# Will this change to a Trainium2 kernel pass its check?

The kernel runs 3 model parts in a row (sana, mpt1b, qwenmoe) on the 8 cores of one Trainium2 chip. It is written with Tile and Bass and kept as a source tree under src/, which a build step joins into one file. The check builds it, runs it in the instruction-level simulator with the race detector on, and compares the outputs with a reference. The source before the change passes.

## The change

~~~diff
--- a/src/common/gains.py
+++ b/src/common/gains.py
@@ -1,17 +1,21 @@
 from src.common.consts import BF, F32, P
 from src.common.ticks import wait
 class Gains:
-    def __init__(self, e, c, shelf, small, vectors):
-        nc, pe, v = e.nc, e.nc.tensor, e.nc.vector
-        n, long = 16 * len(vectors), [name for name, x in vectors if x.shape[0] > 2048]
+    def __init__(self, e, shelf, name, vectors):
+        self.name, self.vectors = name, vectors
+        n = self.n = 16 * len(vectors)
+        long = self.long = [name for name, x in vectors if x.shape[0] > 2048]
         self.col = {name: 16 * i for i, (name, _) in enumerate(vectors)}
         self.tail = {name: n + 2 * i for i, name in enumerate(long)}
-        rows = shelf.put("gain_rows", [n, P], BF, 0, 0)
-        ends = shelf.put("gain_ends", [1, len(long), 192], BF, 0, 0)
-        small.put("gains", [(rows[self.col[m]:self.col[m] + 16, :], x[0:2048].rearrange("(k p) -> k p", p=P)) for m, x in vectors])
-        small.put("gain_ends", [(ends[:, i, :], dict(vectors)[m][2048:2240].unsqueeze(0)) for i, m in enumerate(long)])
-        self.f, self.b = shelf.put("gains_f", [P, P], F32, 0, 5), shelf.put("gains_b", [P, P], BF, 0, 5)
-        small.wait(pe, "gains", "gain_ends")
+        cols = n + 2 * len(long)
+        self.f, self.b = shelf.put(f"{name}_f", [P, cols], F32, 0, 5), shelf.put(f"{name}_b", [P, cols], BF, 0, 5)
+    def load(self, e, rows, ends):
+        self.rows, self.ends = rows, ends
+        e.stream.put(self.name, [(rows[self.col[m]:self.col[m] + 16, :], x[0:2048].rearrange("(k p) -> k p", p=P)) for m, x in self.vectors]
+                     + [(ends[:, i, :], dict(self.vectors)[m][2048:2240].unsqueeze(0)) for i, m in enumerate(self.long)])
+    def turn(self, e, c):
+        pe, v, n, long, rows, ends = e.nc.tensor, e.nc.vector, self.n, self.long, self.rows, self.ends
+        e.stream.wait(pe, self.name)
         wait(pe, (e.dve, c.made))
         main, rest = e.turns.take(pe), e.side.take(pe)
         pe.transpose(main.bf16[:, 0:n], rows[:], c.ident[0:n, 0:n])
--- a/src/common/outputs.py
+++ b/src/common/outputs.py
@@ -1,19 +1,36 @@
-from src.common.consts import BF, P
+from concourse.replica_groups import get_cc_xor_peer_info
 from src.common.ticks import Tick, wait
-class Output:
-    def __init__(self, e, name, rows, cols):
-        self.e, self.buf = e, e.nc.dram_tensor(f"{name}_all", [rows, cols], BF)
+ENGINES = 4
+def few(mask):
+    bits = [i for i in range(16) if mask >> i & 1][:ENGINES]
+    return sum(1 << i for i in bits)
+class Home:
+    def __init__(self, e, name):
+        self.e = e
         self.sent, self.arrive = Tick(e.tc, f"{name}_sent"), Tick(e.tc, f"{name}_here", fresh=True)
-    def send(self, row, rows, parts, ready):
+    def send(self, dst, src, ready):
         g = self.e.nc.gpsimd
         wait(g, *ready)
-        for src, first, n in parts:
-            dst = self.buf[row:row + rows, first:first + n]
-            op = g.remote_dma_broadcast_einops(dst, src, remote_sem=self.arrive.sem, local_sem=self.sent.sem, repeat="R p n -> S p (R n)")
-            self.arrive.n += op.ins.remote_sem_inc()
-            self.sent.n += g.remote_dma_broadcast_local_sem_inc
+        for arm in g.switch_core_id(n=128):
+            r = arm.logical % 8
+            peer = get_cc_xor_peer_info(arm.logical, r)
+            g.remote_dma(dst[:, r], src, self.arrive.sem, self.sent.sem, peer.peer_pid, peer.peer_routing_id, few(peer.peer_dma_mask))
+            if r:
+                g.sem_inc(self.arrive.sem, 8 * ENGINES)
+        self.sent.n += ENGINES
+        self.arrive.n += 8 * ENGINES
     def finish(self):
         wait(self.e.nc.gpsimd, self.arrive.at(), self.sent.at())
-    def store(self, queue, out):
-        queue.dma_start(out=out[:, :], in_=self.buf[:, :])
+class Spread:
+    def __init__(self, e, name):
+        self.e = e
+        self.sent, self.arrive = Tick(e.tc, f"{name}_sent"), Tick(e.tc, f"{name}_here", fresh=True)
+    def send(self, dst, src, ready):
+        g = self.e.nc.gpsimd
+        wait(g, *ready)
+        op = g.remote_dma_broadcast_einops(dst, src, remote_sem=self.arrive.sem, local_sem=self.sent.sem, repeat="R p n -> S p R n")
+        self.arrive.n += op.ins.remote_sem_inc()
+        self.sent.n += g.remote_dma_broadcast_local_sem_inc
+    def finish(self):
+        wait(self.e.nc.gpsimd, self.arrive.at(), self.sent.at())
 
--- a/src/mpt1b/order.py
+++ b/src/mpt1b/order.py
@@ -1,9 +1,9 @@
-from src.common.consts import P
 from src.mpt1b import attend, columns, mlp, prepare, qkv
 from src.qwenmoe import prepare as qprep
 def attention(k, x):
     e, c, m = k.e, k.c, k.m
-    Gm = prepare.make_G(e, m, k.gains, "mpt1b_g_m", [m.G_read])
+    Gm = prepare.make_G(e, m, k.more, "mpt1b_g_m", [m.G_read])
+    load = lambda *pieces: [prepare.load_down(e, m, k.ins, i, k.free_sana if i == 0 else [e.pe.at()]) for i in pieces]
     QK, T, S, X, here, M, C, x2 = {}, {}, {}, {}, {}, {}, {}, {}
     def scored(t):
         T[t] = qkv.turned(e, c, m, t, QK[t])
@@ -14,6 +14,7 @@
     for t in range(3):
         M[t] = columns.merged(e, c, m, t, x[t])
         QK[t] = qkv.queries_keys(e, c, m, t, x[t], k.gw_qkv, M[t], [lambda: scored(t - 1)] if t else [])
+        load(2 * t, 2 * t + 1)
         qkv.values(e, m, t, M[t], [lambda: mixed(t - 1)] if t else [])
     scored(2)
     gw = prepare.fold(e, m, "up", [Gm])
@@ -25,22 +26,25 @@
     mixed(2)
     residual(1, lambda: send(0))
     residual(2, lambda: send(1))
-    qprep.load_values(e, k.q, k.ins, [e.pe.at()])
-    k.keys = [qprep.turn_keys(e, c, k.q, i) for i in range(8)][6:]
+    load(6, 7)
     send(2)
+    k.y0.finish()
     return x2, gw
 def first_tile(k, x2, gw):
-    e, c, m = k.e, k.c, k.m
-    k.M = [columns.merged(e, c, m, 3 + t, x2[t]) for t in range(3)]
+    e, c, m, q = k.e, k.c, k.m, k.q
+    qprep.load_keys(e, q, k.ins, [])
+    qprep.small_loads(e, q, k.ins, [])
+    qprep.load_values(e, q, k.ins, [])
+    k.M = [columns.merged(e, c, m, 3 + t, x2[t]) for t in range(1)]
     k.H = {0: mlp.hidden(e, c, m, 0, x2[0], gw, k.M[0])}
-    for part in k.y0_parts:
-        k.y0.send(*part)
+    e.nc.scalar.preload_act_table_set(k.ROOTS)
+    k.M += [columns.merged(e, c, m, 3 + t, x2[t]) for t in (1, 2)]
     here = mlp.parts(e, m, 0, mlp.turned(e, c, m, 0, k.H[0]))
     k.H[1] = mlp.hidden(e, c, m, 1, x2[1], gw, k.M[1])
-    k.read = [e.pe.at()]
+    k.keys = [qprep.turn_keys(e, c, q, i) for i in range(8)][6:]
     return last(k, 0, here)
 def last(k, t, here):
     y = mlp.summed(k.e, k.c, k.m, t, here)
-    k.y1.send(P * t, P, [(k.m.y1[:, t, :], 0, 2048)], [y])
+    k.y1.send(k.m.y1_all[t][:], k.m.y1[:, t, :], [y])
     return y
 
--- a/src/mpt1b/plan.py
+++ b/src/mpt1b/plan.py
@@ -6,12 +6,13 @@
         a, self.mine = e.arena, mine
         self.w_qkv = a.place("mw_qkv", "M", 0, [P, KT, 3 * COLS], BF, 0, 3)
         self.w_o = a.place("mw_o", "M", 24576, [P, KT, COLS], BF, 0, 3)
-        self.w_up = a.place("mw_up", "D", 0, [P, KT, HIDDEN], BF, 1, 5)
+        self.w_up = a.place("mw_up", "D", 0, [P, KT, HIDDEN], BF, 1, 4)
         self.w_down = a.place("mw_down", "E", 0, [P, HT, D], BF, 3, 5)
         self.xT = [a.place(f"mxT{t}", "XT", 4608 * (5 + t), [P, KT, P], BF, 3, 3) for t in range(TILES)]
-        self.x2T = [a.place(f"mx2T{t}", "XT", 4608 * (5 + t), [P, KT, P], BF, 4, 4 + t // 2) for t in range(TILES)]
+        self.x2T = [a.place(f"mx2T{t}", "XT", 4608 * (5 + t), [P, KT, P], BF, 4, 4) for t in range(TILES)]
         self.mixT = [a.place(f"mmixT{t}", "XT", 4608 * (1 + t), [P, KT, P], BF, 3, 3) for t in range(TILES)]
-        self.got = [a.place(f"mgot{t}", "XT", 4608 * (1 + t), [P, 8, COLS], BF, 4, 5) for t in range(TILES)]
+        self.got = [a.place(f"mgot{t}", "XT", 4608 * (1 + t), [P, 8, COLS], BF, 4, 5 if t else 4) for t in range(TILES)]
+        self.y1_all = [a.place(f"y1_all{t}", "XT", 4608 * i, [P, 8, COLS], BF, 5, 5) for t, i in enumerate((5, 1, 7))]
         self.part = [a.place(f"mpart{i}", "XT", 4608 * 4 * i, [P, D], BF, 4, 5) for i in range(2)]
         s = Shelf(a, "D", 40960)
         self.qkN = [s.put(f"mqkN{i}", [P, 2 * COLS], BF, 3, 3) for i in range(2)]
--- a/src/mpt1b/prepare.py
+++ b/src/mpt1b/prepare.py
@@ -5,10 +5,10 @@
 from src.mpt1b.config import COLS, HIDDEN, HIDE, KT, ROWS, SCALE, T
 def rows_of(dst, w):
     return (dst, w[:, :].rearrange("(k p) n -> p k n", p=P))
-def small_loads(e, m, I, small):
-    here = bass.ds(e.nc.scalar.snap(e.nc.scalar.partition_id() * COLS), COLS)
-    small.put("m_own", [(m.own[:, i, :], I[f"mpt1b_{g}"][here].unsqueeze(0).to_broadcast((P, COLS))) for i, g in enumerate(("g_a", "g_m"))])
-    small.put("m_slope", [(m.slope_bf[:], I["mpt1b_slope"][:].unsqueeze(0).to_broadcast((P, 2)))])
+def small_loads(e, m, I):
+    here = bass.ds(e.nc.sync.snap(e.cuts.pid * COLS), COLS)
+    e.stream.put("m_own", [(m.own[:, i, :], I[f"mpt1b_{g}"][here].unsqueeze(0).to_broadcast((P, COLS))) for i, g in enumerate(("g_a", "g_m"))]
+                 + [(m.slope_bf[:], I["mpt1b_slope"][:].unsqueeze(0).to_broadcast((P, 2)))])
 def load_attention(e, m, I):
     for i, n in enumerate("qkv"):
         e.stream.put(f"m_{n}", [rows_of(m.w_qkv[:, :, COLS * i:COLS * i + COLS], I[f"mpt1b_w_{n}"])])
@@ -26,14 +26,14 @@
     m.md_free, m.up_loads, m.down_loads = [(e.dve, k)] * 3, [], []
     m.xc_free, m.qkN_free, m.hid_free, m.hidT_free, m.part_free = ([none] * 2 for _ in range(5))
     m.p_free, m.pT_free = [none] * 2, [none] * 2
-def alibi(e, m, small, ready):
+def alibi(e, m, ready):
     g, v = e.nc.gpsimd, e.nc.vector
     wait(g, *ready)
     a = e.pool.mark(g.iota(m.gap[:], pattern=[[1, T]], base=-256, channel_multiplier=-1, allow_small_or_imprecise_dtypes=True))
     b = e.pool.mark(g.memset(m.hide[:], 0.0))
     wait(g, (e.pool, b))
     b = e.pool.mark(g.affine_select(out=m.hide[:], in_=m.hide[:], compare_op=ALU.is_ge, fill=HIDE, base=0, pattern=[[-1, P]], channel_multiplier=1))
-    small.wait(v, "m_slope")
+    e.stream.wait(v, "m_own")
     wait(v, (e.pool, b), *ready)
     k = e.dve.mark(v.tensor_scalar(out=m.slope[:, 2:4], in0=m.slope_bf[:], scalar1=1.0 / SCALE, scalar2=None, op0=ALU.mult))
     wait(v, (e.dve, k))
--- a/src/qwenmoe/order.py
+++ b/src/qwenmoe/order.py
@@ -2,8 +2,8 @@
 from src.qwenmoe import attend, rope, tokens
 def attention(k, x):
     e, c, q = k.e, k.c, k.q
-    ready, root = tokens.scaled(e, c, q, k.gains, x, k.read)
-    z = tokens.projected(e, q, k.small, ready, root)
+    ready, root = tokens.scaled(e, c, q, k.more, x, k.read)
+    z = tokens.projected(e, q, ready, root)
     qT, new = rope.query(e, c, q, rope.rotated(e, q, z))
     wait(e.nc.tensor, k.keys[0])
     sc = attend.scores(e, c, q, k.keys[1], qT)
--- a/src/qwenmoe/plan.py
+++ b/src/qwenmoe/plan.py
@@ -4,8 +4,8 @@
 class Plan:
     def __init__(self, e):
         a = e.arena
-        self.keys = a.place("qkeys", "W", 0, [P, PAIRS, 2, P], BF, 3, 5)
-        self.w_q = a.place("qw_q", "W", 16384, [P, KT, COLS], BF, 3, 5)
+        self.keys = a.place("qkeys", "W", 0, [P, PAIRS, 2, P], BF, 4, 5)
+        self.w_q = a.place("qw_q", "W", 16384, [P, KT, COLS], BF, 4, 5)
         self.vals = a.place("qvals", "M", 0, [P, PAIRS, 2, P], BF, 4, 5)
         self.w_kv = a.place("qw_kv", "M", 16384, [P, KT, 2, COLS], BF, 4, 5)
         self.w_o = a.place("qw_o", "D", 32768, [P, KT, COLS], BF, 1, 5)
@@ -19,7 +19,7 @@
         self.mine = s.put("qmine", [P, 2, B], BF, 4, 5)
         self.xT = s.put("qxT", [P, KT, B], BF, 4, 5)
         self.mixT = s.put("qmixT", [P, KT, B], BF, 4, 5)
-        s = Shelf(a, "XT", 4608 * 5)
+        s = Shelf(a, "D")
         self.xg = s.put("qxg", [P, KT, B], BF, 5, 5)
         self.sq = s.put("qsq", [P, KT, B], BF, 5, 5)
         self.sc = s.put("qsc", [B, 2, S + 1], F32, 5, 5)
@@ -28,11 +28,11 @@
         self.qb = s.put("qqb", [B, 2, P], BF, 5, 5)
         self.qT = s.put("qqT", [P, 2, B], BF, 5, 5)
         self.red = s.put("qred", [B, 16], F32, 5, 5)
-        s = Shelf(a, "XT", 4608 * 6)
         self.p = s.put("qp", [B, 2, S + 1], F32, 5, 5)
         self.pb = s.put("qpb", [B, 2, S + 2], BF, 5, 5)
         self.vn = s.put("qvn", [B, 2, P], BF, 5, 5)
         self.dg = s.put("qdg", [B, 2, B], BF, 5, 5)
         self.y2 = s.put("qy2", [B, COLS], BF, 5, 5)
         self.mix = s.put("qmix", [P, 2, B], BF, 5, 5)
+        self.y2_all = a.place("y2_all", "XT", 4608 * 6, [B, 8, COLS], BF, 5, 5)
 
--- a/src/qwenmoe/prepare.py
+++ b/src/qwenmoe/prepare.py
@@ -5,9 +5,9 @@
     return (dst, w[:, :].rearrange("(k p) n -> p k n", p=P))
 def cache(dst, x):
     return (dst[:].rearrange("p i j e -> p i (j e)"), x[:, :, :, :].rearrange("b h (p j) e -> p (b h) (j e)", j=2))
-def small_loads(e, q, I, small, after):
-    small.put("q_b", [(q.b3[:, COLS * i:COLS * i + COLS], I[f"qwenmoe_b_{n}"][:].unsqueeze(0).to_broadcast((B, COLS))) for i, n in enumerate("qkv")], after)
-    small.put("q_cs", [(q.cs[:, i, :], I[f"qwenmoe_{n}"][:, :].to_broadcast((B, 64))) for i, n in enumerate(("cos", "sin"))])
+def small_loads(e, q, I, after):
+    e.stream.put("q_b", [(q.b3[:, COLS * i:COLS * i + COLS], I[f"qwenmoe_b_{n}"][:].unsqueeze(0).to_broadcast((B, COLS))) for i, n in enumerate("qkv")], after)
+    e.stream.put("q_cs", [(q.cs[:, i, :], I[f"qwenmoe_{n}"][:, :].to_broadcast((B, 64))) for i, n in enumerate(("cos", "sin"))])
 def load_keys(e, q, I, after):
     e.stream.put("q_keys", [cache(q.keys, I["qwenmoe_k_past"])], after)
     e.stream.put("q_q", [rows_of(q.w_q[:], I["qwenmoe_w_q"])])
--- a/src/qwenmoe/tokens.py
+++ b/src/qwenmoe/tokens.py
@@ -28,11 +28,11 @@
     bank.free = ((e.act, a),)
     wait(s, (e.act, a))
     return (e.dve, k), (e.act, e.act.mark(s.activation(out=rstd, in_=ln, func=ACT.Exp, scale=-0.5)))
-def projected(e, q, small, ready, root):
+def projected(e, q, ready, root):
     nc, pe, v = e.nc, e.nc.tensor, e.nc.vector
     e.stream.wait(pe, "q_q", "q_k", "q_v")
     wait(pe, ready)
-    small.wait(v, "q_b", "q_cs")
+    e.stream.wait(v, "q_b", "q_cs")
     qk, val = e.acc.take(pe), e.acc.take(pe)
     for out, w in ((qk.f32[0:B, 0:256], lambda k: q.w_q[:, k, :]), (qk.f32[0:B, 256:512], lambda k: q.w_kv[:, k, 0, :]), (val.f32[0:B, 0:256], lambda k: q.w_kv[:, k, 1, :])):
         for k in range(KT):
--- a/src/sana/inputs.py
+++ b/src/sana/inputs.py
@@ -17,7 +17,7 @@
 def turned(e, c, p, gains, t, ready):
     nc, pe, xn, out = e.nc, e.nc.tensor, p.xn[t % 2], p.xt[4 + t]
     wait(pe, (e.dve, ready))
-    for lo, hi in ((0, 8), (8, 16), (16, KT)):
+    for lo, hi in ((0, 7), (7, 13), (13, KT)):
         bank = e.wide.take(pe)
         for k in range(lo, hi):
             src = xn[:, P * k:P * k + P] if k < 16 else xn[:, 2048:2240].rearrange("p (f j) -> p f j", j=2)[:, :, k - 16]
--- a/src/sana/mix.py
+++ b/src/sana/mix.py
@@ -5,7 +5,7 @@
 def mixed(e, c, p, t, ready):
     nc, pe, v, s = e.nc, e.nc.tensor, e.nc.vector, e.nc.scalar
     wait(pe, *ready)
-    banks = e.acc.take(pe), e.acc.take(pe)
+    banks = e.side.take(pe), e.side.take(pe)
     for i, bank in enumerate(banks):
         for g, rows, first, n, at in PIECES:
             last = pe.matmul(bank.f32[0:n, at:at + P], p.bd[0:rows, g, i, first:first + n], p.qT[0:rows, t, g, :], start=True, stop=True)
--- a/src/sana/order.py
+++ b/src/sana/order.py
@@ -1,4 +1,3 @@
-from src.common.consts import P
 from src.mpt1b import columns, prepare as mprep
 from src.qwenmoe import prepare as qprep
 from src.sana import inputs, mix, mlp, prepare, qkv, state
@@ -10,9 +9,10 @@
         T[t] = inputs.turned(e, c, p, k.gains, t, N[t])
         if t < 3:
             N[t + 1] = inputs.normed(e, c, p, t + 1)
-    ready(0), head("k", 0), ready(1), head("k", 1), head("v", 0), head("v", 1)
-    for t in (2, 3):
-        ready(t), head("k", t), head("v", t)
+    ready(0), head("k", 0, lambda: ready(1)), k.more.turn(e, c)
+    G = prepare.make_G(e, p, k.more)
+    head("k", 1), head("v", 0), head("v", 1, lambda: ready(2))
+    head("k", 2, lambda: ready(3)), head("v", 2), head("k", 3), head("v", 3)
     turned = lambda t: qT.__setitem__(t, state.queries(e, c, p, t, A["q", t]))
     mixed = lambda t: here.__setitem__(t, mix.mixed(e, c, p, t, [bd, qT[t]]))
     here = {}
@@ -21,22 +21,21 @@
     head("q", 1, lambda: turned(0))
     head("q", 2, lambda: mixed(0), lambda: turned(1))
     head("q", 3, lambda: mixed(1), lambda: turned(2))
-    mixed(2), turned(3)
     k.phase0 = [e.pe.at()]
-    G = prepare.make_G(e, p, k.gains)
+    e.stream.wait(e.nc.tensor, "s_b_out")
     k.gw = mlp.fold_up(e, p, [G])
-    mixed(3)
+    mixed(2), turned(3), mixed(3)
     return here
 def tail(k, here):
     e, c, p, m = k.e, k.c, k.p, k.m
     load = lambda i: mprep.load_up(e, m, k.ins, i, k.phase0 if i == 0 else [e.pe.at()])
-    k.small.wait(e.nc.vector, "s_gm", "s_xo")
+    e.stream.wait(e.nc.vector, "s_xo", "m_own")
     C, x2, M, H, hid, x = {}, {}, {}, {}, {}, {}
     send = lambda t: x2.__setitem__(t, mlp.send_residual(e, c, p, t, C[t]))
     for t in range(4):
         C[t] = mlp.residual(e, c, p, t, here[t], [lambda: send(t - 1)] if t else [])
         load(t)
-    k.alibi = mprep.alibi(e, m, k.small, k.phase0)
+    k.alibi = mprep.alibi(e, m, k.phase0)
     M = {t: mlp.merged(e, c, p, t, x2[t]) for t in range(2)}
     sent = lambda t: hid.__setitem__(t, mlp.send_hidden(e, c, p, t, H[t]))
     for t in range(4):
@@ -45,22 +44,17 @@
         if t == 1:
             e.nc.scalar.preload_act_table_set(k.ROOTS)
             M |= {t: mlp.merged(e, c, p, t, x2[t]) for t in (2, 3)}
-    Ga = mprep.make_G(e, m, k.gains, "mpt1b_g_a", [])
-    k.small.wait(e.nc.vector, "m_own")
+    qprep.load_out(e, k.q, k.ins, [e.pe.at()])
+    Ga = mprep.make_G(e, m, k.more, "mpt1b_g_a", [])
     gone = lambda t: x.__setitem__(t, columns.send(e, c, m, t, m.xT[t], C[t]))
     for t in range(4):
         y = mlp.output(e, c, p, t, hid[t], [lambda: gone(t - 2)] if t > 1 else [lambda: sent(3)] if t == 0 else [])
-        k.y0_parts.append((P * t, P, [(p.y0[:, t, 0:256], 0, 2048), (p.y0[:, t, 256:280], 2048, 192)], [y]))
         if t > 0:
             C[t - 1] = columns.centred(e, m, t - 1, p.y0[:, t, 0:256], y)
     e.nc.scalar.preload_act_table_set(k.ROOTS)
-    free = [e.pe.at(), e.act.at(), e.dve.at(), *(s.at() for s in e.exchange.sent)]
-    for i in range(8):
-        mprep.load_down(e, m, k.ins, i, free if i == 0 else [])
-    qprep.load_out(e, k.q, k.ins, [])
-    qprep.load_keys(e, k.q, k.ins, [])
-    qprep.small_loads(e, k.q, k.ins, k.small, [e.pe.at()])
+    k.free_sana = [e.pe.at(), e.act.at(), e.dve.at(), *(s.at() for s in e.exchange.sent)]
     k.gw_qkv = mprep.fold(e, m, "qkv", [Ga])
     gone(2)
+    k.y0.send(p.y0_all, p.y0[:], [y])
     return x
 
--- a/src/sana/plan.py
+++ b/src/sana/plan.py
@@ -27,6 +27,8 @@
         self.bd = t.put("sbd", [P, 3, 2, P], BF, 1, 1)
         self.den = [t.put(f"sden{i}", [P, 512], F32, 1, 1) for i in range(2)]
         self.b_qkv = t.put("sb_qkv", [1, 3, HEADS], BF, 0, 0)
+        self.gain_rows, self.gain_ends = t.put("sgain_rows", [32, P], BF, 0, 0), t.put("sgain_ends", [1, 2, 192], BF, 0, 0)
+        self.more_rows, self.more_ends = t.put("smore_rows", [80, P], BF, 0, 0), t.put("smore_ends", [1, 2, 192], BF, 0, 0)
         self.bn = [t.put(f"sbn{i}", [P, 5, 6], F32, 0, 0) for i in range(2)]
         t = Shelf(a, "E", s.offset)
         self.x2 = t.put("sx2", [P, TILES, COLS], F32, 2, 2)
@@ -36,4 +38,5 @@
         self.gw = t.put("sgw", [P, COLS], BF, 2, 2)
         self.mine = [small.put(f"mine{i}", [P, 2, P], BF, 1, 5) for i in range(4)]
         self.y0 = small.put("y0", [P, TILES, COLS], BF, 2, 3)
+        self.y0_all = a.place("y0_all", "W", 0, [P, 8, TILES, COLS], BF, 3, 3)
 
--- a/src/sana/prepare.py
+++ b/src/sana/prepare.py
@@ -1,26 +1,22 @@
 from src.common.consts import ALU
 from src.common.ticks import wait
-from src.sana.config import TILES
 from src.sana.loads import Slices, columns, matrix, mix_order, row, split
-def start_loads(e, p, I, small):
-    nc = e.nc
-    cuts = Slices(nc, nc.sync)
-    e.cuts = cuts
+def first_loads(e, p, I, gains):
+    nc, put = e.nc, e.stream.put
+    cuts = e.cuts = Slices(nc, nc.sync)
     xs = I["sana_x"][:, :].rearrange("(t p) d -> p t d", p=128)
-    put, mat = e.stream.put, lambda m: e.stream.put(f"s_{m}", matrix(p.w[m], I[f"sana_w_{m}"], cuts.heads))
+    mat = lambda m: put(f"s_{m}", matrix(p.w[m], I[f"sana_w_{m}"], cuts.heads))
     tile = lambda t: put(f"x{t}", [(p.x[:, t, :], xs[:, t, :])])
-    tile(0), mat("k"), tile(1), mat("v"), tile(2), tile(3), mat("q")
-    here = Slices(nc, nc.scalar)
-    small.put("s_b_qkv", [(p.b_qkv[:, i, :], I[f"sana_b_{m}"][here.heads].unsqueeze(0)) for i, m in enumerate("qkv")])
-    small.put("s_b_out", [x for i, m in enumerate(("o", "mup", "mdown")) for x in row(p.b_out[:, i, :], I[f"sana_b_{m}"], here)])
-    small.put("s_gm", row(p.gm[:], I["sana_g_m"], here))
-    small.put("s_xo", columns(p.xo, I["sana_x"], here))
+    tile(0), gains.load(e, p.gain_rows, p.gain_ends), mat("k"), tile(1)
+    put("s_b_qkv", [(p.b_qkv[:, i, :], I[f"sana_b_{m}"][cuts.heads].unsqueeze(0)) for i, m in enumerate("qkv")])
+    mat("v"), tile(2), tile(3), mat("q")
 def late_loads(e, p, I):
     zero = e.dve.mark(e.nc.vector.memset(p.w["o"][0:64, 14, :], 0.0))
-    e.stream.put("s_o", mix_order(p.w["o"], I["sana_w_o"], e.cuts))
+    e.stream.put("s_b_out", [x for i, m in enumerate(("o", "mup", "mdown")) for x in row(p.b_out[:, i, :], I[f"sana_b_{m}"], e.cuts)])
+    e.stream.put("s_o", mix_order(p.w["o"], I["sana_w_o"], e.cuts), [(e.dve, zero)])
+    e.stream.put("s_xo", columns(p.xo, I["sana_x"], e.cuts) + row(p.gm[:], I["sana_g_m"], e.cuts))
     for m in ("mup", "mdown"):
         e.stream.put(f"s_{m}", split(p.w[m], I[f"sana_w_{m}"], e.cuts))
-    return e.dve, zero
 def make_G(e, p, gains):
     g, pool = e.nc.gpsimd, e.pool
     g.memset(p.own[:], 1.0)
--- a/src/sana/qkv.py
+++ b/src/sana/qkv.py
@@ -5,7 +5,7 @@
 def head_columns(e, c, p, m, t, ready, meanwhile=()):
     nc, h = e.nc, p.xt[4 + t]
     dst = {"q": p.qN, "k": p.kN, "v": p.vN}[m][:, t, :]
-    e.stream.wait(nc.tensor, f"s_{m}")
+    e.stream.wait(nc.tensor, f"s_{m}", "s_b_qkv")
     wait(nc.tensor, *ready)
     bank = e.acc.take(nc.tensor)
     out = bank.f32[:, 0:HEADS]
--- a/src/schedule.py
+++ b/src/schedule.py
@@ -3,63 +3,70 @@
 from src.common.consts import Consts
 from src.common.env import Env
 from src.common.gains import Gains
-from src.common.outputs import Output
-from src.common.stream import Stream
+from src.common.outputs import Home, Spread
 from src.mpt1b import mlp as mmlp, order as mpt1b, prepare as mprep
 from src.mpt1b.plan import Plan as MptPlan
 from src.qwenmoe import attend as qattend, order as qwenmoe, tokens
 from src.qwenmoe.plan import Plan as QwenPlan
 from src.sana import order as sana, prepare
 from src.sana.plan import Plan as SanaPlan
-VECTORS = ("sana_g_a", "sana_b_a", "sana_g_m", "sana_b_m", "mpt1b_g_a", "mpt1b_g_m", "qwenmoe_g_a")
+FIRST = ("sana_g_a", "sana_b_a")
+MORE = ("sana_g_m", "sana_b_m", "mpt1b_g_a", "mpt1b_g_m", "qwenmoe_g_a")
 class Stack:
     ROOTS = "natural_log_exp_and_others"
     def __init__(self, tc, es, ins):
         self.ins, self.e = ins, Env(tc, es)
-        self.shelf, self.y0_parts = Shelf(self.e.arena, "S"), []
-        self.y0, self.y1, self.y2 = (Output(self.e, n, r, d) for n, r, d in (("y0", 512, 2240), ("y1", 384, 2048), ("y2", 16, 2048)))
+        self.shelf = Shelf(self.e.arena, "S")
+        self.y0, self.y1, self.y2 = Home(self.e, "y0"), Spread(self.e, "y1"), Spread(self.e, "y2")
     def start(self):
         e, ins = self.e, self.ins
         e.nc.scalar.preload_act_table_set(self.ROOTS)
-        self.small = Stream(e.tc, e.nc.scalar, "small", 8)
         self.c = Consts(e, self.shelf)
-        self.gains = Gains(e, self.c, self.shelf, self.small, [(n, ins[n]) for n in VECTORS])
-        self.p = SanaPlan(e, self.shelf)
-        self.m = MptPlan(e, self.shelf, self.p.mine)
-        self.q = QwenPlan(e)
+        self.gains, self.more = (Gains(e, self.shelf, n, [(v, ins[v]) for v in vs]) for n, vs in (("gains", FIRST), ("more_gains", MORE)))
+        p = self.p = SanaPlan(e, self.shelf)
+        self.m, self.q = MptPlan(e, self.shelf, p.mine), QwenPlan(e)
         self.q.ident16 = self.c.ident[0:16, 0:16]
-        prepare.start_loads(e, self.p, ins, self.small)
-        prepare.late_loads(e, self.p, ins)
-        mprep.small_loads(e, self.m, ins, self.small)
+        prepare.first_loads(e, p, ins, self.gains)
+        self.more.load(e, p.more_rows, p.more_ends)
+        prepare.late_loads(e, p, ins)
+        mprep.small_loads(e, self.m, ins)
         mprep.load_attention(e, self.m, ins)
-        prepare.clear(e, self.p)
+        prepare.clear(e, p)
         mprep.start(e, self.m)
-        self.small.wait(e.nc.tensor, "s_b_qkv", "s_b_out")
-    def layers(self):
+        self.gains.turn(e, self.c)
+    def first(self):
+        self.x2, self.gw = mpt1b.attention(self, sana.tail(self, sana.attention(self)))
+        self.e.exchange.finish()
+    def second(self):
         e, c, m, q = self.e, self.c, self.m, self.q
-        x = sana.tail(self, sana.attention(self))
-        x2, gw = mpt1b.attention(self, x)
-        y = mpt1b.first_tile(self, x2, gw)
+        y = mpt1b.first_tile(self, self.x2, self.gw)
         x = tokens.handed_over(e, c, q, m.y1, y)
-        H = self.H[1], mmlp.hidden(e, c, m, 2, x2[2], gw, self.M[2])
+        H = self.H[1], mmlp.hidden(e, c, m, 2, self.x2[2], self.gw, self.M[2])
+        self.read = [e.pe.at()]
         e.nc.scalar.preload_act_table_set(self.ROOTS)
         mix = qwenmoe.attention(self, x)
         here = [mmlp.parts(e, m, t, mmlp.turned(e, c, m, t, H[t - 1])) for t in (1, 2)]
         y = qattend.output(e, c, q, mix)
-        self.y2.send(0, 16, [(q.y2[:], 0, 2048)], [y])
+        self.y2.send(q.y2_all[:], q.y2[:], [y])
         for t in (1, 2):
             mpt1b.last(self, t, here[t - 1])
-    def finish(self):
-        for y in (self.y0, self.y1, self.y2):
-            y.finish()
+        self.y1.finish()
+        self.y2.finish()
         self.e.exchange.finish()
 def run(tc, ins, outs):
+    nc = tc.nc
     with ExitStack() as es:
         k = Stack(tc, es, ins)
-        with tc.tile_critical(name="stack"):
+        with tc.tile_critical(name="first"):
             k.start()
-            k.layers()
-            k.finish()
-        for y, out in zip((k.y0, k.y1, k.y2), outs):
-            y.store(tc.nc.sync, out)
+            k.first()
+        y0 = outs[0][:, :].rearrange("(t p) d -> p t d", p=128)
+        for r in range(8):
+            nc.sync.dma_start(out=y0[:, :, 256 * r:256 * r + 256], in_=k.p.y0_all[:, r, :, 0:256])
+            nc.sync.dma_start(out=y0[:, :, 2048 + 24 * r:2072 + 24 * r], in_=k.p.y0_all[:, r, :, 256:280])
+        with tc.tile_critical(name="second"):
+            k.second()
+        for t in range(3):
+            nc.sync.dma_start(out=outs[1][128 * t:128 * t + 128, :].rearrange("p (r n) -> p r n", r=8), in_=k.m.y1_all[t][:])
+        nc.sync.dma_start(out=outs[2][:, :].rearrange("p (r n) -> p r n", r=8), in_=k.q.y2_all[:])
 
~~~

## Review

The change moves the outputs from DRAM broadcasts to SBUF tiles, splits one critical section in two, and drops the second load queue. Which regions and phases do the Sana tiles hold?

~~~text
$ cat -n src/sana/plan.py | sed -n '1,38p'
1	from src.common.arena import Shelf
2	from src.common.consts import BF, F32, P
3	from src.sana.config import COLS, D, HEADS, KT, TILES
4	class Plan:
5	    def __init__(self, e, small):
6	        a = e.arena
7	        self.w = {m: a.place(f"sw_{m}", "D", 10368 * i, [P, KT, HEADS], BF, 0, 0) for i, m in enumerate("kvq")}
8	        self.x = a.place("sx", "D", 31104, [P, TILES, D], BF, 0, 0)
9	        self.xn = [a.place(f"sxn{i}", "D", 49024 + 4480 * i, [P, D], BF, 0, 0) for i in range(2)]
10	        self.w |= {m: a.place(f"sw_{m}", "W", 10080 * i, [P, KT, COLS], BF, 0, 2) for i, m in enumerate(("o", "mup", "mdown"))}
11	        self.xt = [a.place(f"xt{i}", "XT", 4608 * i, [P, KT, P], BF, 0, 2) for i in range(8)]
12	        s = Shelf(a, "E")
13	        self.b_out = s.put("sb_out", [1, 3, COLS], BF, 0, 2)
14	        self.xo = s.put("sxo", [P, TILES, COLS], BF, 0, 2)
15	        self.gm = s.put("sgm", [P, COLS], BF, 0, 2)
16	        self.rest = [s.put(f"srest{i}", [16, 2, P], BF, 1, 2) for i in range(4)]
17	        self.G = s.put("sG", [P, KT, 32], BF, 0, 2)
18	        self.own = s.put("sown", [P, 8], F32, 0, 2)
19	        self.pick = s.put("spick", [1, 32], BF, 0, 2)
20	        self.stat = [s.put(f"sstat{i}", [P, 8], F32, 0, 2) for i in range(4)]
21	        self.tmp = [s.put(f"stmp{i}", [P, 8], F32, 0, 2) for i in range(4)]
22	        self.stats = [s.put(f"sstats{i}", [P, 8, 8], F32, 0, 2) for i in range(4)]
23	        self.md = [s.put(f"smd{i}", [P, P], BF, 0, 2) for i in range(4)]
24	        t = Shelf(a, "E", s.offset)
25	        self.kN, self.vN, self.qN = (t.put(f"s{m}N", [P, TILES, HEADS], BF, 0, 1) for m in "kvq")
26	        self.qT = t.put("sqT", [P, TILES, 3, P], BF, 0, 1)
27	        self.bd = t.put("sbd", [P, 3, 2, P], BF, 1, 1)
28	        self.den = [t.put(f"sden{i}", [P, 512], F32, 1, 1) for i in range(2)]
29	        self.b_qkv = t.put("sb_qkv", [1, 3, HEADS], BF, 0, 0)
30	        self.bn = [t.put(f"sbn{i}", [P, 5, 6], F32, 0, 0) for i in range(2)]
31	        t = Shelf(a, "E", s.offset)
32	        self.x2 = t.put("sx2", [P, TILES, COLS], F32, 2, 2)
33	        self.xc = [t.put(f"sxc{i}", [P, COLS], BF, 2, 2) for i in range(2)]
34	        self.hid = [t.put(f"shid{i}", [P, COLS], BF, 2, 2) for i in range(2)]
35	        self.rows = [t.put(f"srows{i}", [P, P], BF, 2, 2) for i in range(4)]
36	        self.gw = t.put("sgw", [P, COLS], BF, 2, 2)
37	        self.mine = [small.put(f"mine{i}", [P, 2, P], BF, 1, 5) for i in range(4)]
38	        self.y0 = small.put("y0", [P, TILES, COLS], BF, 2, 3)
~~~

Which MPT tiles lie in regions M, D, E and XT, and which scratch tiles does the new y1_all placement meet?

~~~text
$ cat -n src/mpt1b/plan.py | sed -n '1,45p'
1	from src.common.arena import Shelf
2	from src.common.consts import BF, F32, P
3	from src.mpt1b.config import COLS, D, HIDDEN, HT, KT, T, TILES
4	class Plan:
5	    def __init__(self, e, small, mine):
6	        a, self.mine = e.arena, mine
7	        self.w_qkv = a.place("mw_qkv", "M", 0, [P, KT, 3 * COLS], BF, 0, 3)
8	        self.w_o = a.place("mw_o", "M", 24576, [P, KT, COLS], BF, 0, 3)
9	        self.w_up = a.place("mw_up", "D", 0, [P, KT, HIDDEN], BF, 1, 5)
10	        self.w_down = a.place("mw_down", "E", 0, [P, HT, D], BF, 3, 5)
11	        self.xT = [a.place(f"mxT{t}", "XT", 4608 * (5 + t), [P, KT, P], BF, 3, 3) for t in range(TILES)]
12	        self.x2T = [a.place(f"mx2T{t}", "XT", 4608 * (5 + t), [P, KT, P], BF, 4, 4 + t // 2) for t in range(TILES)]
13	        self.mixT = [a.place(f"mmixT{t}", "XT", 4608 * (1 + t), [P, KT, P], BF, 3, 3) for t in range(TILES)]
14	        self.got = [a.place(f"mgot{t}", "XT", 4608 * (1 + t), [P, 8, COLS], BF, 4, 5) for t in range(TILES)]
15	        self.part = [a.place(f"mpart{i}", "XT", 4608 * 4 * i, [P, D], BF, 4, 5) for i in range(2)]
16	        s = Shelf(a, "D", 40960)
17	        self.qkN = [s.put(f"mqkN{i}", [P, 2 * COLS], BF, 3, 3) for i in range(2)]
18	        self.vN = s.put("mvN", [P, TILES, COLS], BF, 3, 3)
19	        self.qkT = s.put("mqkT", [P, 4, T], BF, 3, 3)
20	        self.s = [s.put(f"ms{h}", [P, T], F32, 3, 3) for h in range(2)]
21	        self.p = [s.put(f"mp{h}", [P, T], BF, 3, 3) for h in range(2)]
22	        self.pT = [s.put(f"mpT{h}", [P, T], BF, 3, 3) for h in range(2)]
23	        self.bias = s.put("mbias", [P, 2, T], F32, 1, 3)
24	        s = Shelf(a, "D", 40960)
25	        self.hid = [s.put(f"mhid{i}", [P, HIDDEN], BF, 4, 5) for i in range(2)]
26	        self.hidT = [s.put(f"mhidT{i}", [P, HT, P], BF, 4, 5) for i in range(2)]
27	        self.gap = a.place("mgap", "D", 40960, [P, T], F32, 1, 1)
28	        self.hide = a.place("mhide", "D", 40960 + 1536, [P, P], F32, 1, 1)
29	        s = small
30	        self.x2 = s.put("mx2", [P, TILES, COLS], F32, 3, 5)
31	        self.y1 = s.put("my1", [P, TILES, COLS], BF, 4, 5)
32	        self.xc = [s.put(f"mxc{i}", [P, COLS], BF, 2, 4) for i in range(2)]
33	        self.own = s.put("mown", [P, 2, COLS], BF, 0, 4)
34	        self.slope_bf = s.put("mslope_bf", [P, 2], BF, 0, 2)
35	        self.slope = s.put("mslope", [P, 4], F32, 0, 2)
36	        self.stat = [s.put(f"mstat{i}", [P, 8], F32, 2, 4) for i in range(2 * TILES)]
37	        self.stats = [s.put(f"mstats{i}", [P, 8, 8], F32, 2, 4) for i in range(2 * TILES)]
38	        self.tmp = [s.put(f"mtmp{i}", [P, 8], F32, 2, 5) for i in range(2 * TILES)]
39	        self.red = [s.put(f"mred{h}", [P, 8], F32, 3, 3) for h in range(2)]
40	        self.md = [s.put(f"mmd{i}", [P, P], BF, 0, 4) for i in range(TILES)]
41	        self.rows = [s.put(f"mrows{i}", [P, P], BF, 2, 5) for i in range(2 * TILES)]
42	        self.G = s.put("mG", [P, 17, 32], BF, 0, 4)
43	        s = Shelf(a, "W", 24576)
44	        self.gw_qkv = s.put("mgw_qkv", [P, 3 * COLS], BF, 3, 3)
45	        self.gw_up = s.put("mgw_up", [P, HIDDEN], BF, 3, 5)
~~~

The old schedule holds one critical section with the stores after it; y0_all takes W 0 to 17920 (8*4*280*2) in phase 3, qkeys W 0 to 16384 later. What do docs say of tile_critical and what orders instructions outside it?

~~~text
$ grep -rnE 'critical|fresh' docs
(library or docs, not printed)
~~~

Which library lines define remote_dma, switch_core_id and get_cc_xor_peer_info?

~~~text
$ grep -rnE 'def (remote_dma|switch_core_id|get_cc_xor_peer_info|remote_dma_broadcast_einops|sem_inc|remote_sem_inc|tile_critical|alloc_semaphore|alloc_sbuf_tensor_at)|remote_dma_broadcast_local_sem_inc' lib/concourse
(library or docs, not printed)
~~~

The first grep pointed to docs 02-tile.md lines 118 to 155, where section bodies are raw code and, without done=, their engines wait at entry and drain at exit. What exactly is waited for, and do DMA transfers count?

~~~text
$ cat -n docs/trainium-docs/programming-models/02-tile.md | sed -n '80,159p'
(library or docs, not printed)
~~~

The second grep pointed to replica_groups.py line 551 for get_cc_xor_peer_info. Which core does get_cc_xor_peer_info(arm.logical, arm.logical % 8) name?

~~~text
$ cat -n lib/concourse/replica_groups.py | sed -n '535,614p'
(library or docs, not printed)
~~~

02-tile.md lines 118-135: by default and without done=, a section's engines drain at exit and wait at entry for the DMAs on Tile's semaphores that were scheduled before it. run() passes neither done= nor sync_engine=, so the y0 stores precede the second section's loads; by replica_groups.py 551-565 the peer that Home picks is logical ^ r, core 0. The new y1_all and y2_all tiles lie on mgot0 and on mx2T0, mx2T1 and mx2T2. In mpt1b/mlp.py, which engines read those tiles last, and what must a peer receive before it sends?

~~~text
$ cat -n src/mpt1b/mlp.py | sed -n '1,63p'
1	from src.common.consts import ACT, ALU
2	from src.common.project import project
3	from src.common.ticks import wait
4	from src.common.turn import turn
5	from src.mpt1b.columns import rows
6	from src.mpt1b.config import COLS, HT, ROWS, TILES
7	def hidden(e, c, m, t, arrived, gw, marks, meanwhile=()):
8	    nc, pe, s, r = e.nc, e.nc.tensor, e.nc.scalar, []
9	    i = TILES + t
10	    e.stream.wait(pe, *m.up_loads)
11	    wait(pe, arrived)
12	    for half in range(2):
13	        lo = 512 * half
14	        bank = e.acc.take(pe)
15	        def closing():
16	            wait(pe, gw, r[0])
17	            return [(m.rows[i][:], m.gw_up[:, lo:lo + 512])]
18	        last = project(pe, bank.f32, lambda k: m.x2T[t][:, k, :], lambda k: m.w_up[:, k, lo:lo + 512], ROWS, closing,
19	                       meanwhile if half else [lambda: r.append(rows(e, c, m, i, marks))])
20	        wait(s, (e.pe, e.pe.mark(last)), marks[1], m.hid_free[t % 2])
21	        k = e.act.mark(s.activation(out=m.hid[t % 2][:, lo:lo + 512], in_=bank.f32, func=ACT.Gelu_apprx_tanh, scale=m.tmp[i][:, 3:4]))
22	        bank.free = ((e.act, k),)
23	    return e.act, k
24	def turned(e, c, m, t, ready):
25	    hid = m.hid[t % 2]
26	    bank, mark = turn(e, c, [(hid[:, 128 * j:128 * j + 128], 128) for j in range(HT)], [ready])
27	    m.hid_free[t % 2] = mark
28	    v = e.nc.vector
29	    wait(v, mark, m.hidT_free[t % 2])
30	    k = e.dve.mark(v.tensor_copy(m.hidT[t % 2][:].rearrange("p j t -> p (j t)"), bank.bf16))
31	    bank.free = ((e.dve, k),)
32	    return e.dve, k
33	def parts(e, m, t, ready):
34	    nc, pe = e.nc, e.nc.tensor
35	    e.stream.wait(pe, *m.down_loads)
36	    part, marks = m.part[t % 2], []
37	    wait(pe, ready)
38	    slot = e.exchange.slot()
39	    for n in range(4):
40	        bank = e.acc.take(pe)
41	        for k in range(HT):
42	            last = pe.matmul(bank.f32, m.hidT[t % 2][:, k, :], m.w_down[:, k, 512 * n:512 * n + 512], start=k == 0, stop=k == HT - 1)
43	        mark = e.pe.mark(last)
44	        eng, tick, copy = (nc.scalar, e.act, nc.scalar.copy) if n % 2 else (nc.vector, e.dve, nc.vector.tensor_copy)
45	        wait(eng, (e.pe, mark), m.part_free[t % 2])
46	        k = tick.mark(copy(part[:, 512 * n:512 * n + 512], bank.f32))
47	        bank.free = ((tick, k),)
48	        marks.append((tick, k))
49	    m.hidT_free[t % 2] = (e.pe, mark)
50	    here = e.exchange.send(f"part{t}", [(m.got[t][:], part[:], "rearrange", "R p (S n) -> S p R n")], slot, marks[2:])
51	    m.part_free[t % 2] = e.exchange.sent[slot].at()
52	    return here
53	def summed(e, c, m, t, arrived):
54	    nc, pe, v = e.nc, e.nc.tensor, e.nc.vector
55	    wait(pe, arrived)
56	    bank = e.acc.take(pe)
57	    out = bank.f32[:, 0:COLS]
58	    for r in range(8):
59	        last = pe.matmul(out, c.ident[:], m.got[t][:, r, :], start=r == 0, stop=r == 7)
60	    wait(v, (e.pe, e.pe.mark(last)))
61	    k = e.dve.mark(v.tensor_tensor(out=m.y1[:, t, :], in0=out, in1=m.x2[:, t, :], op=ALU.add))
62	    bank.free = ((e.dve, k),)
63	    return e.dve, k
~~~

mpt1b/mlp.py lines 48-50 and 55-63 order parts, sums and sends. Stack.read, now taken after the third hidden, guards the Qwen scratch that moves onto w_up bytes in D. In tokens.py, which engine writes qxg first, where is k.read waited on, and what do handed_over and scaled hold?

~~~text
$ cat -n src/qwenmoe/tokens.py | sed -n '1,45p'
1	from src.common.consts import ACT, ALU, P
2	from src.common.ticks import wait
3	from src.common.turn import turn
4	from src.qwenmoe.config import B, COLS, D, EPS_COL, KT
5	def handed_over(e, c, q, y1, ready):
6	    bank, mark = turn(e, c, [(y1[0:32, 0, P * j:P * j + P], P) for j in range(2)], [ready])
7	    v = e.nc.vector
8	    wait(v, mark)
9	    src = bank.bf16[:, 0:256].rearrange("p (j t) -> p j t", j=2)[:, :, 0:32].rearrange("p j (b two) -> p j b two", two=2)
10	    k = e.dve.mark(v.tensor_copy(q.mine[:], src[:, :, :, 1]))
11	    bank.free = ((e.dve, k),)
12	    slot = e.exchange.slot()
13	    return e.exchange.send("qx", [(q.xT[:], q.mine[:], "repeat", "R p j b -> S p (R j) b")], slot, [(e.dve, k)])
14	def scaled(e, c, q, gains, arrived, free):
15	    nc, v, s = e.nc, e.nc.vector, e.nc.scalar
16	    wait(v, arrived, *free)
17	    a = e.dve.mark(v.tensor_tensor(out=q.sq[:], in0=q.xT[:], in1=q.xT[:], op=ALU.mult))
18	    i = gains.col["qwenmoe_g_a"]
19	    g = gains.f[:, i:i + KT].unsqueeze(2).to_broadcast((P, KT, B))
20	    k = e.dve.mark(v.tensor_tensor(out=q.xg[:], in0=q.xT[:], in1=g, op=ALU.mult))
21	    bank = e.side.take(nc.tensor)
22	    wait(nc.tensor, (e.dve, a))
23	    for i in range(KT):
24	        last = nc.tensor.matmul(bank.f32[0:B, 0:1], q.sq[:, i, :], c.ones[:, 0:1], start=i == 0, stop=i == KT - 1)
25	    wait(s, (e.pe, e.pe.mark(last)))
26	    ln, rstd = q.red[:, 0:1], q.red[:, 1:2]
27	    a = e.act.mark(s.activation(out=ln, in_=bank.f32[0:B, 0:1], func=ACT.Ln, bias=c.eps[0:B, EPS_COL:EPS_COL + 1], scale=1.0 / D))
28	    bank.free = ((e.act, a),)
29	    wait(s, (e.act, a))
30	    return (e.dve, k), (e.act, e.act.mark(s.activation(out=rstd, in_=ln, func=ACT.Exp, scale=-0.5)))
31	def projected(e, q, small, ready, root):
32	    nc, pe, v = e.nc, e.nc.tensor, e.nc.vector
33	    e.stream.wait(pe, "q_q", "q_k", "q_v")
34	    wait(pe, ready)
35	    small.wait(v, "q_b", "q_cs")
36	    qk, val = e.acc.take(pe), e.acc.take(pe)
37	    for out, w in ((qk.f32[0:B, 0:256], lambda k: q.w_q[:, k, :]), (qk.f32[0:B, 256:512], lambda k: q.w_kv[:, k, 0, :]), (val.f32[0:B, 0:256], lambda k: q.w_kv[:, k, 1, :])):
38	        for k in range(KT):
39	            last = pe.matmul(out, q.xg[:, k, :], w(k), start=k == 0, stop=k == KT - 1)
40	    wait(v, (e.pe, e.pe.mark(last)), root)
41	    rstd = q.red[:, 1:2]
42	    a = e.dve.mark(v.scalar_tensor_tensor(out=q.qkv[:, 0:512], in0=qk.f32[0:B], scalar=rstd, in1=q.b3[:, 0:512], op0=ALU.mult, op1=ALU.add))
43	    b = e.dve.mark(v.scalar_tensor_tensor(out=q.vn[:].rearrange("p h n -> p (h n)"), in0=val.f32[0:B, 0:256], scalar=rstd, in1=q.b3[:, 512:768], op0=ALU.mult, op1=ALU.add))
44	    qk.free, val.free = ((e.dve, a),), ((e.dve, b),)
45	    return e.dve, b
~~~

tokens.py line 16 waits for k.read before sq and xg are written. y0_all takes W 0 to 17920, where sw_o and sw_mup lie at 0 and 10080. In src/sana/mlp.py, which calls read those two weights, and does output wait for every core's hidden columns before y exists?

~~~text
$ cat -n src/sana/mlp.py | sed -n '1,80p'
1	from src.common.consts import ACT, ALU
2	from src.common.norm import centre, merge, turn_rows
3	from src.common.project import column_sums, project
4	from src.common.ticks import wait
5	from src.common.turn import turn
6	from src.sana.config import COLS, EPS_COL, MIX_ROWS, ROWS
7	def pieces(x):
8	    rest = x[:, 256:280].rearrange("p (f j) -> p f j", j=2)
9	    return [(x[:, 0:128], 128), (x[:, 128:256], 128), (rest[:, :, 0], 12), (rest[:, :, 1], 12)]
10	def out_of_bank(e, p, bank, turned, engine, tick):
11	    slot = e.exchange.slot(engine)
12	    wait(engine, turned)
13	    copy = engine.copy if engine is e.nc.scalar else engine.tensor_copy
14	    copy(p.mine[slot][:], bank.bf16[:, 0:256].rearrange("p (j t) -> p j t", j=2))
15	    m = tick.mark(copy(p.rest[slot][0:12], bank.bf16[0:12, 256:512].rearrange("p (j t) -> p j t", j=2)))
16	    bank.free = ((tick, m),)
17	    return slot, (tick, m)
18	def spread(p, slot, dst):
19	    return [(dst[:, 0:16, :], p.mine[slot][:], "repeat", "R p j t -> S p (R j) t"),
20	            (dst[0:96, 16:18, :], p.rest[slot][0:12], "repeat", "R p j t -> S (R p) j t")]
21	def residual(e, c, p, t, arrived, meanwhile=()):
22	    nc, v, src = e.nc, e.nc.vector, p.xt[t]
23	    e.stream.wait(nc.tensor, "s_o")
24	    wait(nc.tensor, arrived)
25	    bank = e.acc.take(nc.tensor)
26	    out = bank.f32[:, 0:COLS]
27	    last = project(nc.tensor, out, lambda k: src[:, k, :], lambda k: p.w["o"][:, k, :], MIX_ROWS,
28	                   [(c.ones[0:1, :], p.b_out[:, 0, :])], meanwhile)
29	    wait(v, (e.pe, e.pe.mark(last)))
30	    m = e.dve.mark(v.tensor_tensor(out=p.x2[:, t, :], in0=out, in1=p.xo[:, t, :], op=ALU.add))
31	    bank.free = ((e.dve, m),)
32	    wait(v, (e.dve, m), p.xc_free[t % 2])
33	    return centre(e, p.x2[:, t, :], p.stat[t], p.xc[t % 2][:], p.gm[:])
34	def send_residual(e, c, p, t, centred):
35	    bank, turned = turn(e, c, pieces(p.xc[t % 2]), [(e.dve, centred)])
36	    p.xc_free[t % 2] = turned
37	    slot, m = out_of_bank(e, p, bank, turned, e.nc.scalar, e.act)
38	    stats = (p.stats[t][:], p.stat[t][:], "repeat", "R p s -> S p R s")
39	    return e.exchange.send(f"x2{t}", [stats, *spread(p, slot, p.xt[4 + t])], slot, [m, (e.dve, centred)])
40	def fold_up(e, p, ready):
41	    nc = e.nc
42	    e.stream.wait(nc.tensor, "s_mup")
43	    wait(nc.tensor, *ready)
44	    bank = e.side.take(nc.tensor)
45	    out = bank.f32[:, 0:COLS]
46	    last = column_sums(nc.tensor, out, p.G, lambda k: p.w["mup"][:, k, :], ROWS, [(p.pick[:], p.b_out[:, 1, :])])
47	    wait(nc.vector, (e.pe, e.pe.mark(last)))
48	    m = e.dve.mark(nc.vector.tensor_copy(p.gw[:], out))
49	    bank.free = ((e.dve, m),)
50	    return e.dve, m
51	def merged(e, c, p, t, arrived):
52	    wait(e.nc.vector, arrived)
53	    return merge(e, p.stats[t][:], c.eps[:, EPS_COL:EPS_COL + 1], p.tmp[t], p.md[t][:], p.tmp[t][:, 3:4], True)
54	def hidden(e, c, p, t, arrived, gw, marks, meanwhile=()):
55	    nc, src, rows = e.nc, p.xt[4 + t], []
56	    wait(nc.tensor, arrived)
57	    bank = e.acc.take(nc.tensor)
58	    out = bank.f32[:, 0:COLS]
59	    def closing():
60	        wait(nc.tensor, gw, rows[0])
61	        return [(p.rows[t][:], p.gw[:])]
62	    last = project(nc.tensor, out, lambda k: src[:, k, :], lambda k: p.w["mup"][:, k, :], ROWS, closing,
63	                   [*meanwhile, lambda: rows.append(turn_rows(e, c, p.md[t][:], p.rows[t][:], marks))])
64	    wait(nc.scalar, (e.pe, e.pe.mark(last)), marks[1], p.hid_free[t % 2])
65	    m = e.act.mark(nc.scalar.activation(out=p.hid[t % 2][:], in_=out, func=ACT.Gelu_apprx_tanh, scale=p.tmp[t][:, 3:4]))
66	    bank.free = ((e.act, m),)
67	    return e.act, m
68	def send_hidden(e, c, p, t, ready):
69	    bank, turned = turn(e, c, pieces(p.hid[t % 2]), [ready])
70	    p.hid_free[t % 2] = turned
71	    slot, m = out_of_bank(e, p, bank, turned, e.nc.vector, e.dve)
72	    return e.exchange.send(f"hid{t}", spread(p, slot, p.xt[t]), slot, [m])
73	def output(e, c, p, t, arrived, meanwhile=()):
74	    nc, v, src = e.nc, e.nc.vector, p.xt[t]
75	    e.stream.wait(nc.tensor, "s_mdown")
76	    wait(nc.tensor, arrived)
77	    bank = e.acc.take(nc.tensor)
78	    out = bank.f32[:, 0:COLS]
79	    last = project(nc.tensor, out, lambda k: src[:, k, :], lambda k: p.w["mdown"][:, k, :], ROWS,
80	                   [(c.ones[0:1, :], p.b_out[:, 2, :])], meanwhile)
~~~

y0_all is filled on core 0 alone, so cores 1-7 store stale W bytes. Does the library flag such a read, or compare the outputs of those cores?

~~~text
$ grep -rnE 'another tensor|[Uu]ninitiali[sz]ed (read|memory|SBUF|PSUM|data)|never written|unwritten|(results?|outputs?)\[0\] of core|core 0'"'"'s (output|result)|outputs? (of|from) (core|rank) 0|stale (owner|tensor|read)' lib/concourse
(library or docs, not printed)
~~~

The grep pointed to bass_interp_rust.pyi line 462: by default the simulator raises on a read of unwritten bytes or another tensor's bytes. It showed no comparison of outputs per core, so that stays open. Does the run stop at the y0 stores on cores 1-7?

## Verdict

1. The change replaces DRAM broadcasts with SBUF tiles, splits the section in two, drops the small queue and moves loads, banks and scratch.
2. Sections: run() passes neither done= nor sync_engine=, so by the defaults of 02-tile.md 118-135 the stores, which conflict with the first body, wait for its engines, and the second body's engines wait at entry for the stores scheduled before it; load_keys over y0_all is ordered.
3. Senders into W: y needs every core's hid3 (sana/mlp.py 72-76), sent after hidden(3), the last reader of sw_mup. Closed.
4. y1_all: each parts(t) follows hidden(t), which reads mx2T of that t; y1.send(0) waits for summed(0) before parts(1), closing mgot0.
5. Qwen scratch on w_up: tokens.py 16 waits for k.read, now after hidden(2). Closed for sq and xg; later writers likely follow.
6. Main risk: Home sends to logical ^ (logical % 8), which is core 0 (replica_groups.py 551-565). Cores 1-7 just add 32 to arrive, yet run() stores y0_all everywhere. There the bytes W 0-17920 were written as sw_o and sw_mup. bass_interp_rust.pyi 461-462 says such a read raises by default; that it covers DMA reads is likely, not read. Result: bad read.

Forecast: bad read.

## The check

~~~text
tile_stack_sana_mpt1b_qwenmoe.py: 39 modules, 1395 lines
E   concourse.bass_interp.WorkerFailure: Worker process crashed during simulation: 2 (exit code 1), 3 (exit code 1), 5 (exit code 1), 6 (exit code 1), 7 (exit code 1)
E   Worker 2 raised RuntimeError: Attempt to read data for sbuf tensor timed_kernel/y0_all_194 (id: 88) accessed memory that's potentially conflicting with
E     - timed_kernel/sw_o_128 (debug: Some(OpDebugInfo(OpDebugInfoData { op_name: None, tensorizer_id: None, filename: Some("tile_stack_sana_mpt1b_qwenmoe.py"), lineno: Some(33), bass_funcname: Some("common_arena__Arena.place"), kernel_name: Some("test_tile_stack_sana_mpt1b_qwenmoe:timed_kernel"), 
E    [len(self.mem_ids) = 193]
E   caused by RuntimeError: in instruction I-2771: OpDebugInfo(OpDebugInfoData { op_name: None, tensorizer_id: None, filename: Some("tile_stack_sana_mpt1b_qwenmoe.py"), lineno: Some(1377), bass_funcname: Some("schedule__run"), kernel_name: Some("test_tile_stack_sana_mpt1b_qwenmoe:timed_kernel"), 
E   (The other workers' errors are in this exception's `raised`, and on stderr.)
1 failed
~~~

## Finding the cause

The message lists workers 2, 3, 5, 6 and 7 as crashed and names, for worker 2, a read of y0_all over sw_o bytes, from an instruction of schedule's run. The cure depends on which outputs count. Which test-utility lines gather the cores' outputs and compare them with the reference?

~~~text
$ grep -rnE 'assert_allclose|allclose\(|compare_|expected to be the same|all_cores|out_?shard|for core|core_outputs|per_core|\[0\]\b.*(result|output)|(result|output)s?\[0\]' lib/concourse/bass_test_utils.py
(library or docs, not printed)
~~~

The failed read comes from the check that bytes were last written through the tensor read. Which lines of check.log show the test and the cores?

~~~text
$ grep -rnE 'Worker [0-9]|test_|assert|compare|output|def ' check.log
16:Worker 5 failed:
17:RuntimeError: in instruction I-2771: OpDebugInfo(OpDebugInfoData { op_name: None, tensorizer_id: None, filename: Some("tile_stack_sana_mpt1b_qwenmoe.py"), lineno: Some(1377), bass_funcname: Some("schedule__run"), kernel_name: Some("test_tile_stack_sana_mpt1b_qwenmoe:timed_kernel"),
36:Worker 2 failed:
37:RuntimeError: in instruction I-2771: OpDebugInfo(OpDebugInfoData { op_name: None, tensorizer_id: None, filename: Some("tile_stack_sana_mpt1b_qwenmoe.py"), lineno: Some(1377), bass_funcname: Some("schedule__run"), kernel_name: Some("test_tile_stack_sana_mpt1b_qwenmoe:timed_kernel"),
56:Worker 3 failed:
57:RuntimeError: in instruction I-2771: OpDebugInfo(OpDebugInfoData { op_name: None, tensorizer_id: None, filename: Some("tile_stack_sana_mpt1b_qwenmoe.py"), lineno: Some(1377), bass_funcname: Some("schedule__run"), kernel_name: Some("test_tile_stack_sana_mpt1b_qwenmoe:timed_kernel"),
76:Worker 6 failed:
77:RuntimeError: in instruction I-2771: OpDebugInfo(OpDebugInfoData { op_name: None, tensorizer_id: None, filename: Some("tile_stack_sana_mpt1b_qwenmoe.py"), lineno: Some(1377), bass_funcname: Some("schedule__run"), kernel_name: Some("test_tile_stack_sana_mpt1b_qwenmoe:timed_kernel"),
96:Worker 7 failed:
97:RuntimeError: in instruction I-2771: OpDebugInfo(OpDebugInfoData { op_name: None, tensorizer_id: None, filename: Some("tile_stack_sana_mpt1b_qwenmoe.py"), lineno: Some(1377), bass_funcname: Some("schedule__run"), kernel_name: Some("test_tile_stack_sana_mpt1b_qwenmoe:timed_kernel"),
130:E   Worker 2 raised RuntimeError: Attempt to read data for sbuf tensor timed_kernel/y0_all_194 (id: 88) accessed memory that's potentially conflicting with
131:E     - timed_kernel/sw_o_128 (debug: Some(OpDebugInfo(OpDebugInfoData { op_name: None, tensorizer_id: None, filename: Some("tile_stack_sana_mpt1b_qwenmoe.py"), lineno: Some(33), bass_funcname: Some("common_arena__Arena.place"), kernel_name: Some("test_tile_stack_sana_mpt1b_qwenmo
133:E   caused by RuntimeError: in instruction I-2771: OpDebugInfo(OpDebugInfoData { op_name: None, tensorizer_id: None, filename: Some("tile_stack_sana_mpt1b_qwenmoe.py"), lineno: Some(1377), bass_funcname: Some("schedule__run"), kernel_name: Some("test_tile_stack_sana_mpt1b_qwenmoe:
~~~

check.log names I-2771 on sync at joined line 1377 for workers 2, 3, 5, 6 and 7, and never worker 1. The grep pointed to bass_test_utils.py lines 1229-1257 for results per core. Are outputs of every core handed to the comparison?

~~~text
$ cat -n lib/concourse/bass_test_utils.py | sed -n '1215,1275p'
(library or docs, not printed)
~~~

What do the lines of check.log around the traceback say of the read, the engine and the test call?

~~~text
$ cat -n check.log | sed -n '76,134p'
76	Worker 6 failed:
77	RuntimeError: in instruction I-2771: OpDebugInfo(OpDebugInfoData { op_name: None, tensorizer_id: None, filename: Some("tile_stack_sana_mpt1b_qwenmoe.py"), lineno: Some(1377), bass_funcname: Some("schedule__run"), kernel_name: Some("test_tile_stack_sana_mpt1b_qwenmoe:timed_kernel"), ant_traceback: Some("  File \"test_sim_stack_sana_mpt1b_qwenmoe.py\", line 1161, in test_tile_stack_sana_mpt1b_qwenmoe\n    _rtest()\n  File \"test_sim_stack_sana_mpt1b_qwenmoe.py\", line 867, in test_tile_stack_sana_mpt1b_qwenmoe\n    _ret = tile_stack_sana_mpt1b_qwenmoe_kernel(tc, ins, outs)\n  File \"src/main.py:11, in tile_stack_sana_mpt1b_qwenmoe_kernel\n    schedule__run(tc, ins, outs)\n  File \"src/schedule.py:65, in schedule__run\n    nc.sync.dma_start(out=y0[:, :, 256 * r:256 * r + 256], in_=k.p
93	RuntimeError: Attempt to read data for sbuf tensor timed_kernel/y0_all_194 (id: 88) accessed memory that's potentially conflicting with
96	Worker 7 failed:
97	RuntimeError: in instruction I-2771: OpDebugInfo(OpDebugInfoData { op_name: None, tensorizer_id: None, filename: Some("tile_stack_sana_mpt1b_qwenmoe.py"), lineno: Some(1377), bass_funcname: Some("schedule__run"), kernel_name: Some("test_tile_stack_sana_mpt1b_qwenmoe:timed_kernel"), ant_traceback: Some("  File \"test_sim_stack_sana_mpt1b_qwenmoe.py\", line 1161, in test_tile_stack_sana_mpt1b_qwenmoe\n    _rtest()\n  File \"test_sim_stack_sana_mpt1b_qwenmoe.py\", line 867, in test_tile_stack_sana_mpt1b_qwenmoe\n    _ret = tile_stack_sana_mpt1b_qwenmoe_kernel(tc, ins, outs)\n  File \"src/main.py:11, in tile_stack_sana_mpt1b_qwenmoe_kernel\n    schedule__run(tc, ins, outs)\n  File \"src/schedule.py:65, in schedule__run\n    nc.sync.dma_start(out=y0[:, :, 256 * r:256 * r + 256], in_=k.p
113	RuntimeError: Attempt to read data for sbuf tensor timed_kernel/y0_all_194 (id: 88) accessed memory that's potentially conflicting with
129	E   concourse.bass_interp.WorkerFailure: Worker process crashed during simulation: 2 (exit code 1), 3 (exit code 1), 5 (exit code 1), 6 (exit code 1), 7 (exit code 1)
130	E   Worker 2 raised RuntimeError: Attempt to read data for sbuf tensor timed_kernel/y0_all_194 (id: 88) accessed memory that's potentially conflicting with
[cut]
~~~

The cause on cores 1-7 is clear from Home.send; the shape of the cure depends on how a broadcast checks its access patterns. Which lines of bass.py describe repeat in remote_dma_broadcast_einops?

~~~text
$ grep -rnE 'repeat=|`repeat`|``repeat``|"repeat"' lib/concourse/bass.py
(library or docs, not printed)
~~~

bass_test_utils.py 1229-1257 take outputs per core; the bass.py grep gave two pass-through lines. Does a y0 broadcast into every core's y0_all cure the read?

The message names a read of y0_all over bytes last written as sw_o, in the store at src/schedule.py line 65. The change set this off with Home: send gives remote_dma the peer logical ^ (logical % 8), so all 8 slices of y0_all land on core 0 alone. Cores 1-7 send their slice away and add 8*4 = 32 to their own arrive semaphore, so y0.finish passes there though nothing has been written to y0_all. run() then stores y0_all on every core, and on cores 1-7 W 0-17920 still holds sw_o (0-10080) and the start of sw_mup. The old Output broadcast y0 to every core. Spread does the same into SBUF; the hid3 exchange, which y needs from every core, keeps each receiver's sw_o and sw_mup reads ahead of it.

~~~diff
--- a/src/common/outputs.py
+++ b/src/common/outputs.py
@@ -1,26 +1,4 @@
-from concourse.replica_groups import get_cc_xor_peer_info
 from src.common.ticks import Tick, wait
-ENGINES = 4
-def few(mask):
-    bits = [i for i in range(16) if mask >> i & 1][:ENGINES]
-    return sum(1 << i for i in bits)
-class Home:
-    def __init__(self, e, name):
-        self.e = e
-        self.sent, self.arrive = Tick(e.tc, f"{name}_sent"), Tick(e.tc, f"{name}_here", fresh=True)
-    def send(self, dst, src, ready):
-        g = self.e.nc.gpsimd
-        wait(g, *ready)
-        for arm in g.switch_core_id(n=128):
-            r = arm.logical % 8
-            peer = get_cc_xor_peer_info(arm.logical, r)
-            g.remote_dma(dst[:, r], src, self.arrive.sem, self.sent.sem, peer.peer_pid, peer.peer_routing_id, few(peer.peer_dma_mask))
-            if r:
-                g.sem_inc(self.arrive.sem, 8 * ENGINES)
-        self.sent.n += ENGINES
-        self.arrive.n += 8 * ENGINES
-    def finish(self):
-        wait(self.e.nc.gpsimd, self.arrive.at(), self.sent.at())
 class Spread:
     def __init__(self, e, name):
         self.e = e
--- a/src/sana/order.py
+++ b/src/sana/order.py
@@ -55,6 +55,6 @@
     k.free_sana = [e.pe.at(), e.act.at(), e.dve.at(), *(s.at() for s in e.exchange.sent)]
     k.gw_qkv = mprep.fold(e, m, "qkv", [Ga])
     gone(2)
-    k.y0.send(p.y0_all, p.y0[:], [y])
+    k.y0.send(p.y0_all[:].rearrange("p r t n -> p r (t n)"), p.y0[:].rearrange("p t n -> p (t n)"), [y])
     return x
 
--- a/src/schedule.py
+++ b/src/schedule.py
@@ -3,7 +3,7 @@
 from src.common.consts import Consts
 from src.common.env import Env
 from src.common.gains import Gains
-from src.common.outputs import Home, Spread
+from src.common.outputs import Spread
 from src.mpt1b import mlp as mmlp, order as mpt1b, prepare as mprep
 from src.mpt1b.plan import Plan as MptPlan
 from src.qwenmoe import attend as qattend, order as qwenmoe, tokens
@@ -17,7 +17,7 @@
     def __init__(self, tc, es, ins):
         self.ins, self.e = ins, Env(tc, es)
         self.shelf = Shelf(self.e.arena, "S")
-        self.y0, self.y1, self.y2 = Home(self.e, "y0"), Spread(self.e, "y1"), Spread(self.e, "y2")
+        self.y0, self.y1, self.y2 = (Spread(self.e, n) for n in ("y0", "y1", "y2"))
     def start(self):
         e, ins = self.e, self.ins
         e.nc.scalar.preload_act_table_set(self.ROOTS)
~~~

The build likely accepts the broadcast with y0's tiles flattened to rows of 4*280 columns. Every core should then read y0_all bytes written through y0_all, the conflict with sw_o should go away, and the check likely passes with all three outputs matching the reference.

~~~text
tile_stack_sana_mpt1b_qwenmoe.py: 39 modules, 1373 lines
Relative error of output 0 in the simulator: 2.703e-03
Relative error of output 1 in the simulator: 4.014e-03
Relative error of output 2 in the simulator: 4.846e-03
1 passed
~~~

The fix was run again with one part left out at a time (lines of the changed kernel):
- src/common/outputs.py:1: not needed, the check passes without it.
- src/common/outputs.py:3: not needed, the check passes without it.
- src/sana/order.py:58: needed; without it: E   TypeError: 'SBTensorHandle' object is not an instance of 'AP'
- src/schedule.py:6: not needed, the check passes without it.
- src/schedule.py:20: needed; without it: E   concourse.bass_interp.WorkerFailure: Worker process crashed during simulation: 2 (exit code 1), 3 (exit code 1), 4 (exit code 1), 5 (exit code 1), 6 (exit code 1), 7 (exit code 1), 8 (exit code 1)

What is left of the fix, which passes:

~~~diff
--- a/src/sana/order.py
+++ b/src/sana/order.py
@@ -55,6 +55,6 @@
     k.free_sana = [e.pe.at(), e.act.at(), e.dve.at(), *(s.at() for s in e.exchange.sent)]
     k.gw_qkv = mprep.fold(e, m, "qkv", [Ga])
     gone(2)
-    k.y0.send(p.y0_all, p.y0[:], [y])
+    k.y0.send(p.y0_all[:].rearrange("p r t n -> p r (t n)"), p.y0[:].rearrange("p t n -> p (t n)"), [y])
     return x
 
--- a/src/schedule.py
+++ b/src/schedule.py
@@ -17,7 +17,7 @@
     def __init__(self, tc, es, ins):
         self.ins, self.e = ins, Env(tc, es)
         self.shelf = Shelf(self.e.arena, "S")
-        self.y0, self.y1, self.y2 = Home(self.e, "y0"), Spread(self.e, "y1"), Spread(self.e, "y2")
+        self.y0, self.y1, self.y2 = (Spread(self.e, n) for n in ("y0", "y1", "y2"))
     def start(self):
         e, ins = self.e, self.ins
         e.nc.scalar.preload_act_table_set(self.ROOTS)
~~~

## Why

In src/common/outputs.py, Home.send directs every core's y0 slice to core 0. The other seven cores add 8*4 = 32 to their own arrive semaphore, so y0.finish passes there with nothing written through y0_all. run() in src/schedule.py stores y0_all on every core; the check reported that store in worker 2 as a read conflicting with sw_o, which lies on the same W bytes. With y0 sent by Spread the check passed; with that edit at src/schedule.py:20 left out, workers 2 to 8 crashed, though the printed line does not give their read. In the source before the change and in the version that passed, y0 was broadcast to every core that stored it; the failing change stored y0_all on every core but filled it on core 0 alone.

Read before the verdict: src/sana/plan.py:1-38, src/mpt1b/plan.py:1-45, docs/trainium-docs/programming-models/02-tile.md:80-159, lib/concourse/replica_groups.py:535-614, src/mpt1b/mlp.py:1-63, src/qwenmoe/tokens.py:1-45, src/sana/mlp.py:1-80.
